# Will this change to a Trainium2 kernel pass its check?

The kernel runs 3 model parts in a row (loftr, citri, dsdec) on the 8 cores of one Trainium2 chip. It is written with Tile and Bass and kept as a source tree under src/, which a build step joins into one file. The check builds it, runs it in the instruction-level simulator with the race detector on, and compares the outputs with a reference. The source before the change passes.

## The change

~~~diff
--- a/src/citri/conv.py
+++ b/src/citri/conv.py
@@ -2,8 +2,8 @@
 from src.common.ops import OP, spread
 from src.common.gemm import product
 BANKS = (0, 1, 7)
-def diagonals(k, n, blocks):
-    k.nc.gpsimd.wait_ge(k.act, n.act)
+def diagonals(k, n, act, blocks):
+    k.nc.gpsimd.wait_ge(k.act, act)
     for b in blocks:
         taps = k.a.vc2[:, 0:88].rearrange("p (j b) -> p j b", b=8)[:, :, b]
         k.nc.gpsimd.affine_select(out=k.a.diag[:, b], in_=spread(taps, 2, 128), compare_op=OP.is_equal, fill=0.0, base=0,
--- a/src/citri/load.py
+++ b/src/citri/load.py
@@ -11,8 +11,7 @@
     consts.rows(k.nc.sync, k.small.citri, k.a.vr2b, [k.ins["citri_" + v] for v in ("g_a0", "b_a0", "b_up0", "b_down0", "b_sq0", "b_ex0", "ls0")])
 def taps(k, n):
     k.nc.tensor.wait_ge(k.small.taps, 16)
-    k.nc.tensor.wait_ge(k.dve, n.dve)
-    return consts.turn(k, n, k.a.vr2, 88, 7, k.a.vc2[:, 0:88])
+    return consts.turn(k, n, k.a.vr2, 88, 0, k.a.vc2[:, 0:88])
 def columns(k, n, bank):
     k.nc.tensor.wait_ge(k.small.citri, 112)
     n = consts.turn(k, n, k.a.vr2b, 49, bank, k.a.vc2[:, 88:137])
--- a/src/loftr/load.py
+++ b/src/loftr/load.py
@@ -1,7 +1,7 @@
 import concourse.bass as bass
 from src.citri import load as citri
 from src.common import consts, stream
-from src.loftr.plan import WQ
+from src.loftr.plan import WO, WQ
 def weights(k, *names):
     tiles = dict(w_k=k.a.wk, w_v=k.a.wv, w_q=k.a.wq, w_o=k.a.wo, w_mup=k.a.wmup, w_mdown=k.a.wmdown)
     return [(tiles[name][:], k.ins["loftr_" + name].rearrange("(b p) c -> p b c", p=128), ()) for name in names]
@@ -18,7 +18,7 @@
     consts.edges(k, sp, pid)
     consts.rows(sp, k.small.loftr, a.vr1b, [ins["loftr_" + v] for v in ("g_m", "b_m", "b_mup", "b_mdown")])
     sp.wait_ge(k.small.values, 32)
-    stream.run(k, WQ, weights(k, "w_q"))
+    stream.run(k, WO, weights(k, "w_o"))
     consts.rows(act, k.small.gains, a.vr1, [ins["loftr_g_a"], ins["loftr_b_a"]])
     act.preload_act_table_set("natural_log_exp_and_others")
     act.wait_ge(k.dve, 2)
@@ -28,7 +28,10 @@
     bias(act, k.small.loftr, 2, "b_q")
     bias(act, k.small.loftr, 3, "b_o")
     citri.vectors(k)
+def queries(k):
+    ((out, src, _),) = weights(k, "w_q")
+    k.nc.scalar.dma_start(out=out, in_=src).then_inc(k.ring[WQ], 16)
 def columns(k, n):
     k.nc.tensor.wait_ge(k.small.loftr, 96)
-    return consts.turn(k, n, k.a.vr1b, 20, 3, k.a.vc1[:, 8:28])
+    return consts.turn(k, n, k.a.vr1b, 20, 7, k.a.vc1[:, 8:28])
 
--- a/src/loftr/oproj.py
+++ b/src/loftr/oproj.py
@@ -13,11 +13,11 @@
         ins = add(k, b, a.brow[:, 3, c], a.e0[:])
     ins.then_inc(k.pe, 1)
     return n._replace(pe=n.pe + 1)
-def run(k, n):
+def run(k, n, dve):
     nc, a = k.nc, k.a
     stream.wait(nc.tensor, k, WO)
     for h in range(2):
-        nc.tensor.wait_ge(k.dve, n.dve - 1 + h)
+        nc.tensor.wait_ge(k.dve, dve - 1 + h)
         for b in range(4):
             for i in (2 * h, 2 * h + 1):
                 ins = add(k, b, a.wo[:, i, b * 128:b * 128 + 128], a.mixT[:, i, :], stop=i == 3)
--- a/src/loftr/plan.py
+++ b/src/loftr/plan.py
@@ -1,8 +1,8 @@
 WQ, WO, WMUP, WMDOWN = 0, 1, 3, 8
 STATE = (
-    "ident ones5 ones10 ones11 e0 eps edge x vr1 vr1b brow vc1 xh st1 mv1 rs1 hT neg ek kk vv qT sn sd wk wv wq vr2 vr2b "
+    "ident ones5 ones10 ones11 e0 eps edge x vr1 brow vc1 xh st1 mv1 rs1 hT neg ek kk vv qT sn sd wk wv wq wo vr2 vr2b vr1b "
 )
 DENSE = (
-    "ident eps edge vr2 vr2b gl lat0 lat1 lat2 lat3 latT0 latT1 latT2 wuk wq3 sall sn sd qT neg mixT brow wo x1b ones5 mu1 c1 c1q rs2 h2 gb1 vc1 wmup hid1 wmdown y0c y0o "
+    "ident eps e0 x edge vr1b vr2 vr2b gl lat0 lat1 lat2 lat3 latT0 latT1 latT2 wuk wq3 sall sn sd qT neg mixT brow wo x1b ones5 mu1 c1 c1q rs2 h2 gb1 vc1 wmup hid1 wmdown y0c y0o "
 )
 
--- a/src/schedule.py
+++ b/src/schedule.py
@@ -28,6 +28,7 @@
         n = r = norm.rows(k, n, 0, s.act)
         consts.warm(k, 3, 24)
         n, ready = norm.blocks(k, n, 0, r.pe, g.act)
+        load.queries(k)
         n = s = norm.stats(k, n, 1)
         n = p = kv.first(k, n, 0, ready)
         n = u = norm.rows(k, n, 1, s.act)
@@ -49,8 +50,6 @@
         kv.state(k, f, 0, k.mark.state)
         n = kv.state(k, n, 1, k.mark.state)
         n = query.project(k, n)
-        n = load.columns(k, n)
-        n = oproj.begin(k, n)
         n = consts.means(k, n)
         close(k, n, "state")
     return n
@@ -63,16 +62,18 @@
 def second(k, n):
     a = k.a
     with section(k, "dense", "4567", plan1.DENSE + plan2.DENSE, ("begun", 1, "h3 y0r"), ("norm3", 1, "wup", "0123")):
-        k.nc.sync.wait_ge(k.dve, n.dve)
-        n = mlp.bias(k, n)
-        wo, up, rest = load.weights(k, "w_o", "w_mup", "w_mdown")
-        stream.run(k, plan1.WO, [wo, load3.cache(k, 0), *stream.pieces(up), load3.cache(k, 1), *stream.pieces(rest)])
-        n = load2.taps(k, n)
-        n = conv.diagonals(k, n, range(8))
-        n = down.begin(k, n)
+        k.nc.sync.wait_ge(k.dve, n.dve - 3)
+        up, rest = load.weights(k, "w_mup", "w_mdown")
+        stream.run(k, plan3.LAT[0], [load3.cache(k, 0), *stream.pieces(up), load3.cache(k, 1), *stream.pieces(rest)])
         n = state.total(k, n)
         n = query.mix(k, n)
-        n = o = oproj.run(k, n)
+        m = n
+        n = oproj.begin(k, n)
+        n = load.columns(k, load2.taps(k, n))
+        n = conv.diagonals(k, n, n.act - 1, range(8))
+        n = down.begin(k, n)
+        n = o = oproj.run(k, n, m.dve)
+        n = mlp.bias(k, n)
         late = []
         def more(n):
             late.extend((n.pe, ((0, 7, n.act - 1, 0),)))
~~~

## Review

The diff moves load.columns and oproj.begin from the first section of src/schedule.py to the second, and load2.taps to a later place within the second. In what order do the sections of that file, as it stands, issue their calls?

~~~text
$ cat -n src/schedule.py | sed -n '1,80p'
1	from src.citri import conv, down, gate, pair, up
2	from src.citri import load as load2
3	from src.citri import norm as norm2
4	from src.citri import out as out2
5	from src.citri import plan as plan2
6	from src.common import consts, rows, stream
7	from src.common.kernel import START
8	from src.common.sections import close, section, solo
9	from src.dsdec import cache, context, final, latent, scores, vectors, weights
10	from src.dsdec import down as down3
11	from src.dsdec import load as load3
12	from src.dsdec import mlp as mlp3
13	from src.dsdec import oproj as oproj3
14	from src.dsdec import plan as plan3
15	from src.dsdec import query as query3
16	from src.loftr import kv, load, mlp, norm, oproj, out, query, state
17	from src.loftr import plan as plan1
18	def first(k):
19	    with section(k, "state", "01234567", plan1.STATE, ("state", 4, "ssend")):
20	        load.start(k)
21	        n = consts.fixed(k, START)
22	        n = kv.counts(k, state.blank(k, n))
23	        k.nc.tensor.wait_ge(k.dve, 1)
24	        consts.warm(k, 3, 38)
25	        n = g = norm.gains(k, n)
26	        consts.warm(k, 3, 8)
27	        n = s = norm.stats(k, n, 0)
28	        n = r = norm.rows(k, n, 0, s.act)
29	        consts.warm(k, 3, 24)
30	        n, ready = norm.blocks(k, n, 0, r.pe, g.act)
31	        n = s = norm.stats(k, n, 1)
32	        n = p = kv.first(k, n, 0, ready)
33	        n = u = norm.rows(k, n, 1, s.act)
34	        n = m = kv.low(k, n, 0, p.pe)
35	        n, ready = norm.blocks(k, n, 1, u.pe, g.act)
36	        n = e = kv.power(k, n, 0, m.dve)
37	        k.nc.tensor.wait_ge(k.pool, 3)
38	        n = p = kv.second(k, n, 0, ready)
39	        n = m = kv.low(k, n, 1, p.pe)
40	        n = kv.keys(k, n, 0, e.act)
41	        n = p = kv.first(k, n, 1)
42	        n = e = kv.power(k, n, 1, m.dve)
43	        n = kv.values(k, n, 0, p.pe)
44	        n = p = kv.second(k, n, 1)
45	        f = n
46	        n = kv.keys(k, n, 1, e.act)
47	        n = kv.values(k, n, 1, p.pe)
48	        consts.warm(k, 5, 4)
49	        kv.state(k, f, 0, k.mark.state)
50	        n = kv.state(k, n, 1, k.mark.state)
51	        n = query.project(k, n)
52	        n = load.columns(k, n)
53	        n = oproj.begin(k, n)
54	        n = consts.means(k, n)
55	        close(k, n, "state")
56	    return n
57	def between(k, b, bank):
58	    before = []
59	    def wait(n):
60	        before.append(n.pe)
61	        return cache.turned(k, n, b, (bank,))
62	    return wait, lambda n: cache.copied(k, n, b, (bank,), before[0], alone=True)
63	def second(k, n):
64	    a = k.a
65	    with section(k, "dense", "4567", plan1.DENSE + plan2.DENSE, ("begun", 1, "h3 y0r"), ("norm3", 1, "wup", "0123")):
66	        k.nc.sync.wait_ge(k.dve, n.dve)
67	        n = mlp.bias(k, n)
68	        wo, up, rest = load.weights(k, "w_o", "w_mup", "w_mdown")
69	        stream.run(k, plan1.WO, [wo, load3.cache(k, 0), *stream.pieces(up), load3.cache(k, 1), *stream.pieces(rest)])
70	        n = load2.taps(k, n)
71	        n = conv.diagonals(k, n, range(8))
72	        n = down.begin(k, n)
73	        n = state.total(k, n)
74	        n = query.mix(k, n)
75	        n = o = oproj.run(k, n)
76	        late = []
77	        def more(n):
78	            late.extend((n.pe, ((0, 7, n.act - 1, 0),)))
79	            return cache.turned(k, n, 1, late[1])
80	        n = mlp.norm(k, n, *between(k, 0, (3, 4, 0, 0)), more)
~~~

The lines gave the order: section "state" ends with load.columns, oproj.begin and consts.means at lines 52-54, and section "dense" takes over; what n.dve - 3 reaches is not shown. The diff drops the tensor wait on k.dve in taps of src/citri/load.py and sets bank 0 in consts.turn. What does that file wait for around taps, and what feeds k.small.taps?

~~~text
$ cat -n src/citri/load.py | sed -n '1,40p'
1	from src.common import consts
2	def up(k):
3	    w = k.ins["citri_w_up0"].rearrange("(b p) c -> p b c", p=128)
4	    return [(k.a.wup[:, 4 * i:4 * i + 4, :], w[:, 4 * i:4 * i + 4, :], ()) for i in range(2)]
5	def second(k, o):
6	    return [(k.a.wdown[:], k.ins["citri_w_down0"].rearrange("(b p) c -> p b c", p=128), ((k.pe, o),)),
7	            (k.a.wsq[:], k.ins["citri_w_sq0"].rearrange("(b p) c -> p b c", p=128), ())]
8	def excite(k):
9	    return k.a.wex[:], k.ins["citri_w_ex0"][:, :], ()
10	def vectors(k):
11	    consts.rows(k.nc.sync, k.small.citri, k.a.vr2b, [k.ins["citri_" + v] for v in ("g_a0", "b_a0", "b_up0", "b_down0", "b_sq0", "b_ex0", "ls0")])
12	def taps(k, n):
13	    k.nc.tensor.wait_ge(k.small.taps, 16)
14	    k.nc.tensor.wait_ge(k.dve, n.dve)
15	    return consts.turn(k, n, k.a.vr2, 88, 7, k.a.vc2[:, 0:88])
16	def columns(k, n, bank):
17	    k.nc.tensor.wait_ge(k.small.citri, 112)
18	    n = consts.turn(k, n, k.a.vr2b, 49, bank, k.a.vc2[:, 88:137])
19	    k.nc.scalar.wait_ge(k.act, n.act)
20	    k.nc.scalar.mul(k.a.gl[:, 0, :], k.a.vc2[:, 129:137], 0.5).then_inc(k.act, 1)
21	    return n._replace(act=n.act + 1)
~~~

The lines showed taps waiting for k.small.taps and for k.dve at n.dve before consts.turn on bank 7; what feeds k.small.taps is not in them and stays open. Following consts.turn, consts.means, consts.edges and consts.rows from the diff: which PSUM bank, engine and waits does turn use, and what does means write?

~~~text
$ cat -n src/common/consts.py | sed -n '1,75p'
1	import math
2	import concourse.bass as bass
3	import numpy as np
4	from src.common import transposes
5	from src.common.ops import AF, OP
6	from src.loftr.config import EPS, EPS_MIX, NP, ROWS, SMALL
7	def fixed(k, n):
8	    nc, a = k.nc, k.a
9	    for t, v in ((a.ones5[:], 1 / 512), (a.brow[:], 0.0), (a.e0[:], 0.0)):
10	        nc.vector.memset(t, v).then_inc(k.dve, 1)
11	    nc.vector.wait_ge(k.dve, n.dve + 3)
12	    for t, v in ((a.e0[0:1, :], 1.0), *((a.eps[:, i:i + 1], v) for i, v in enumerate((EPS, EPS_MIX, EPS_MIX * SMALL, math.log(SMALL))))):
13	        nc.vector.memset(t, v).then_inc(k.dve, 1)
14	    nc.gpsimd.memset(a.ident[:], 0.0).then_inc(k.pool, 1)
15	    nc.gpsimd.wait_ge(k.pool, n.pool + 1)
16	    nc.gpsimd.affine_select(out=a.ident[:], in_=a.ident[:], compare_op=OP.not_equal, fill=1.0, base=0, pattern=[[-1, 128]], channel_multiplier=1).then_inc(k.pool, 1)
17	    nc.gpsimd.memset(a.hT[:, :, NP:], 0.0).then_inc(k.pool, 1)
18	    return n._replace(dve=n.dve + 8, pool=n.pool + 3)
19	def means(k, n):
20	    for t, v in ((k.a.ones10[:], 1 / 1024), (k.a.ones11[:], 1 / 2048)):
21	        k.nc.vector.memset(t, v).then_inc(k.dve, 1)
22	    return n._replace(dve=n.dve + 2)
23	def warm(k, bank, count):
24	    for i in range(count):
25	        k.nc.tensor.matmul(k.a.f32(bank)[:, 0:128], k.a.ones5[:], k.a.ones5[:], start=True, stop=True)
26	def edges(k, engine, pid):
27	    table = np.ones((8, 128, 4), np.float32)
28	    own = np.zeros(256, np.float32)
29	    for first, count, before, after in ROWS:
30	        own[first + before:first + count - after] = 1
31	    table[:, :, 0] = own[:128]
32	    table[:, :64, 1] = table[:, 64:, 1] = own[128:192]
33	    table[0, :, 2] = 0
34	    table[7, :, 3] = 0
35	    masks = k.nc.inline_tensor(table, name="masks")
36	    engine.dma_start(out=k.a.edge[:], in_=masks[bass.ds(pid, 1), :, :].rearrange("o p f -> (o p) f")).then_inc(k.small.edge, 16)
37	def rows(engine, sem, tile, vectors):
38	    at = 0
39	    for v in vectors:
40	        flat = v.rearrange("(r c) -> r c", c=128) if len(v.shape) == 1 else v.rearrange("j (b c) -> (j b) c", c=128)
41	        engine.dma_start(out=tile[at:at + flat.shape[0], :], in_=flat).then_inc(sem, 16)
42	        at += flat.shape[0]
43	def turn(k, n, rows, count, bank, out):
44	    nc, a = k.nc, k.a
45	    transposes.turn(k, bank, ((rows[0:count, :], 0),)).then_inc(k.pe, 1)
46	    nc.scalar.wait_ge(k.pe, n.pe + 1)
47	    nc.scalar.activation(out=out, in_=a.bf(bank)[:, 0:count], func=AF.Copy).then_inc(k.act, 1)
48	    return n._replace(pe=n.pe + 1, act=n.act + 1)
~~~

consts.turn puts a transpose into the given bank on k.pe with no wait of its own, then an nc.scalar copy at lines 45-47; consts.means writes ones10 and ones11 with two k.dve increments. In the diff oproj.begin now runs after the mix with turn on banks 0 and 7 after it; which banks does src/loftr/oproj.py accumulate into, and does bank 0 hold an open sum then?

~~~text
$ cat -n src/loftr/oproj.py | sed -n '1,50p'
1	from src.common import stream
2	from src.loftr.config import NP, TILES
3	from src.loftr.plan import WO
4	def add(k, b, w, x, start=False, stop=False, cols=slice(0, NP)):
5	    at = (b % 2) * NP
6	    return k.nc.tensor.matmul(k.a.f32(5 + b // 2)[:, at + cols.start:at + cols.stop], w, x, start=start, stop=stop, skip_group_check=True)
7	def begin(k, n):
8	    a = k.a
9	    for b in range(4):
10	        c = slice(b * 128, b * 128 + 128)
11	        for t, (first, m) in enumerate(TILES):
12	            add(k, b, a.x[:m, t, c], a.ident[:m, :m], start=b % 2 == 0 and t == 0, cols=slice(first, first + m))
13	        ins = add(k, b, a.brow[:, 3, c], a.e0[:])
14	    ins.then_inc(k.pe, 1)
15	    return n._replace(pe=n.pe + 1)
16	def run(k, n):
17	    nc, a = k.nc, k.a
18	    stream.wait(nc.tensor, k, WO)
19	    for h in range(2):
20	        nc.tensor.wait_ge(k.dve, n.dve - 1 + h)
21	        for b in range(4):
22	            for i in (2 * h, 2 * h + 1):
23	                ins = add(k, b, a.wo[:, i, b * 128:b * 128 + 128], a.mixT[:, i, :], stop=i == 3)
24	            if h and b % 2:
25	                ins.then_inc(k.pe, 1)
26	    return n._replace(pe=n.pe + 2)
~~~

oproj.add accumulates in banks 5 and 6 at line 6, so the turn banks 0 and 7 hold no part of that sum. The open hazards are bank 0, which taps now writes after query.mix without its k.dve wait, bank 7, and oproj.begin's writes to banks 5 and 6. Which banks does query.mix from src/schedule.py line 74 use, and who reads them last?

~~~text
$ cat -n src/loftr/query.py | sed -n '1,60p'
1	from src.common import stream
2	from src.common.ops import AF, OP
3	from src.loftr.config import NP, SMALL
4	from src.loftr.plan import WQ
5	from src.common.gemm import block, product
6	QUERIES = (4, 7)
7	def project(k, n):
8	    nc, a = k.nc, k.a
9	    stream.wait(nc.tensor, k, WQ)
10	    nc.tensor.wait_ge(k.small.loftr, 96)
11	    for h in range(2):
12	        for b in (2 * h, 2 * h + 1):
13	            out = a.f32(QUERIES[h])[:, (b % 2) * NP:(b % 2) * NP + NP]
14	            ins = product(k, out, [(block(a.brow, 2, b), a.e0[:])] + [(block(a.wq, i, b), a.hT[:, i, 0:NP]) for i in range(4)])
15	        ins.then_inc(k.pe, 1)
16	    for h in range(2):
17	        nc.vector.wait_ge(k.pe, n.pe + h + 1)
18	        nc.vector.tensor_scalar(a.neg[:, h, 0:2 * NP], a.f32(QUERIES[h])[:, 0:2 * NP], 0.0, None, OP.min).then_inc(k.dve, 1)
19	    for h in range(2):
20	        ek = a.ek[:, h, 0:2 * NP]
21	        nc.scalar.wait_ge(k.dve, n.dve + h + 1)
22	        nc.scalar.activation(out=ek, in_=a.neg[:, h, 0:2 * NP], func=AF.Exp).then_inc(k.act, 1)
23	        nc.vector.wait_ge(k.act, n.act + h + 1)
24	        out = a.qT[:, 2 * h:2 * h + 2, :].rearrange("p b c -> p (b c)")
25	        nc.vector.scalar_tensor_tensor(out, a.f32(QUERIES[h])[:, 0:2 * NP], 0.0, ek, OP.max, OP.add).then_inc(k.dve, 1)
26	    return n._replace(pe=n.pe + 2, act=n.act + 2, dve=n.dve + 4)
27	def mix(k, n):
28	    nc, a = k.nc, k.a
29	    for h in range(2):
30	        for i, (w, bank) in enumerate(((a.sd, 3), (a.sn, 1))):
31	            if h == 0:
32	                nc.tensor.wait_ge(k.act, n.act - 1 + i)
33	                nc.tensor.wait_ge(k.dve, n.dve - 1 + i)
34	            for g in (2 * h, 2 * h + 1):
35	                ins = nc.tensor.matmul(a.f32(bank + h)[:, (g % 2) * NP:(g % 2) * NP + NP], w[:, g, :], a.qT[:, g, :], start=True, stop=True)
36	            ins.then_inc(k.pe, 1)
37	        den = a.neg[:, h, 0:2 * NP]
38	        nc.scalar.wait_ge(k.pe, n.pe + 2 * h + 1)
39	        nc.scalar.activation(out=den, in_=a.f32(3 + h)[:, 0:2 * NP], func=AF.Ln, scale=SMALL, bias=a.eps[:, 2:3]).then_inc(k.act, 1)
40	        nc.scalar.wait_ge(k.act, n.act + 2 * h + 1)
41	        nc.scalar.activation(out=den, in_=den, func=AF.Exp, scale=-1.0, bias=a.eps[:, 3:4]).then_inc(k.act, 1)
42	        nc.vector.wait_ge(k.pe, n.pe + 2 * h + 2)
43	        nc.vector.wait_ge(k.act, n.act + 2 * h + 2)
44	        nc.vector.tensor_tensor(a.mixT[:, 2 * h:2 * h + 2, :].rearrange("p b c -> p (b c)"), a.f32(1 + h)[:, 0:2 * NP], den, OP.mult).then_inc(k.dve, 1)
45	    return n._replace(pe=n.pe + 4, act=n.act + 4, dve=n.dve + 2)
~~~

query.mix uses banks 3 and 4 at lines 30, 35 and 39 and banks 1 and 2 at lines 35 and 44, so not 0; bank 7 is read by nc.vector in project at line 25. The diff sends w_q on k.ring[WQ] by hand and starts stream.run at LAT[0]. How does src/common/stream.py index the ring, on which queue does it issue, and what do its waits expect?

~~~text
$ cat -n src/common/stream.py | sed -n '1,60p'
1	from src.common.kernel import RING
2	def run(k, first, loads):
3	    sp = k.nc.sync
4	    for i, (out, src, credits) in enumerate(loads, first):
5	        if i >= RING:
6	            sp.wait_ge(k.ring[i % RING], 16 * (i // RING))
7	        for sem, value in credits:
8	            sp.wait_ge(sem, value)
9	        sp.dma_start(out=out, in_=src).then_inc(k.ring[i % RING], 16)
10	PIECES = 4
11	def pieces(load):
12	    out, src, credits = load
13	    m = out.shape[1] // PIECES
14	    return [(out[:, i * m:i * m + m], src[:, i * m:i * m + m], () if i else credits) for i in range(PIECES)]
15	def landed(k, i):
16	    return k.ring[i % RING], 16 * (i // RING + 1)
17	def wait(engine, k, i, count=1):
18	    for j in range(count):
19	        engine.wait_ge(*landed(k, i + j))
20	def release(k):
21	    k.tc.no_sync_barrier()
22	    k.nc.gpsimd.nop().then_inc(k.go, 1)
23	    k.tc.no_sync_barrier()
24	def behind(k, i):
25	    k.nc.sync.wait_ge(k.go, i)
~~~

stream.run counts slots from first and adds 16 to k.ring[i % RING] on nc.sync; w_o by slot WO and w_q by slot WQ keep separate rings. Open: the sync wait lowered to n.dve - 3. How does section, used at line 65 of src/schedule.py, place its tiles, and what waits does it set at the boundary?

~~~text
$ cat -n src/common/sections.py | sed -n '1,70p'
1	CLOSERS = 4
2	def section(k, name, banks, names, *ready):
3	    done = {(getattr(k.fin, name), CLOSERS): k.a.pick(names, banks)} | {(getattr(k.mark, m), value): k.a.pick(*what) for m, value, *what in ready}
4	    return k.tc.tile_critical(name=name, done=done)
5	def solo(k, mark, *tensors):
6	    return k.tc.tile_critical(name=mark, done={(getattr(k.mark, mark), 1): list(tensors)})
7	def close(k, n, name):
8	    for engine, sem, count in ((k.nc.tensor, k.pe, n.pe), (k.nc.scalar, k.act, n.act), (k.nc.vector, k.dve, n.dve), (k.nc.gpsimd, k.pool, n.pool)):
9	        engine.wait_ge(sem, count)
10	        engine.nop().then_inc(getattr(k.fin, name), 1)
~~~

section declares its tiles in tile_critical with fin and mark semaphores and gives no offsets; close lets four engines signal fin after their own counts. Whether nc.sync waits at the boundary was not shown. Following the tiles of DENSE and STATE in the diff, where in src/ are wo, wmup, wmdown, lat0, vr1b, ek, ones10 and x given memory?

~~~text
$ grep -rnE '["'"'"'( ](wo|wmup|lat0|vr1b|vr2|ek|ones10|latT0|vc2)["'"'"' ,:=(]' src
src/citri/plan.py:3:    "ones10 vc2 diag wdown wsq vr3 vc3 csb cs turn ub mu2 c2 c2q rs3 pat qs qpad whose "
src/citri/plan.py:6:    "brow pat y0o gb2 h3 h3p hid2 vc2 wup wdown wsq ysb wgate latT3 vc3 wq3 wkv wex "
src/schedule.py:68:        wo, up, rest = load.weights(k, "w_o", "w_mup", "w_mdown")
src/common/arena.py:14:    ("ident", [128, 128], BF), ("ones5", [128, 128], BF), ("ones10", [128, 128], BF), ("ones11", [128, 128], BF),
src/common/arena.py:16:    ("vr1", [8, 128], BF), ("vr1b", [20, 128], BF), ("vc1", [128, 28], F32), ("vr2", [88, 128], BF), ("vr2b", [57, 128], BF), ("vc2", [128, 145], F32),
src/common/arena.py:22:    ("hT", [128, 4, 192], BF), ("neg", [128, 2, 512], F32), ("ek", [128, 2, 512], BF), ("kk", [128, 2, 512], BF), ("vv", [128, 2, 4, 129], BF),
src/common/arena.py:48:W1 = [("wk", [128, 4, 512], BF), ("wv", [128, 4, 512], BF), ("wq", [128, 4, 512], BF), ("wo", [128, 4, 512], BF)]
src/common/arena.py:51:W2 = [("wmup", [128, 4, 1024], BF), ("wmdown", [128, 8, 512], BF)]
src/loftr/query.py:20:        ek = a.ek[:, h, 0:2 * NP]
src/loftr/query.py:25:        nc.vector.scalar_tensor_tensor(out, a.f32(QUERIES[h])[:, 0:2 * NP], 0.0, ek, OP.max, OP.add).then_inc(k.dve, 1)
src/loftr/plan.py:3:    "ident ones5 ones10 ones11 e0 eps edge x vr1 vr1b brow vc1 xh st1 mv1 rs1 hT neg ek kk vv qT sn sd wk wv wq vr2 vr2b "
src/loftr/plan.py:6:    "ident eps edge vr2 vr2b gl lat0 lat1 lat2 lat3 latT0 latT1 latT2 wuk wq3 sall sn sd qT neg mixT brow wo x1b ones5 mu1 c1 c1q rs2 h2 gb1 vc1 wmup hid1 wmdown y0c y0o "
src/dsdec/plan.py:3:    "ident eps e2r sq sqb vc2 gl wex wuk x3f x3 x3q r3 r3c ones10 wq3 wkv qn qr turn wukT rot rotT lat4 lat5 latT4 latT5 wuv0 wdown hid2 precv yT y0o y1T "
src/dsdec/plan.py:6:    "ones5 ident eps qall qpad kvall latn lsq newg lrs vc3 krt turn latT0 latT1 latT2 latT3 latT4 latT5 rotT newT P smx sown snew dg PT whose pn PTn lat0 lat1 lat2 lat3 lat4 lat5 ctxT wuv0 wuv1 wuv2 "
~~~

The grep placed the declarations in src/common/arena.py: constants at 14-16, hT, neg and ek at 22, W1 with wq and wo at 48, W2 with wmup and wmdown at 51. The remaining question on bytes is which tiles share memory: how does src/common/arena.py lay lat0, wmup, wo, x, e0, vr1b and ek against each other?

~~~text
$ cat -n src/common/arena.py | sed -n '10,88p'
10	        out[name] = (base, shape, dtype)
11	        base += -(-size // 32) * 32
12	    return out, base
13	CONST = [
14	    ("ident", [128, 128], BF), ("ones5", [128, 128], BF), ("ones10", [128, 128], BF), ("ones11", [128, 128], BF),
15	    ("e0", [128, 184], BF), ("edge", [128, 4], F32), ("eps", [128, 4], F32), ("brow", [128, 4, 512], BF),
16	    ("vr1", [8, 128], BF), ("vr1b", [20, 128], BF), ("vc1", [128, 28], F32), ("vr2", [88, 128], BF), ("vr2b", [57, 128], BF), ("vc2", [128, 145], F32),
17	    ("vr3", [36, 128], BF), ("vc3", [128, 36], F32), ("turn", [64, 64], BF),
18	    ("whose", [96, 2, 6], BF), ("cs", [64, 2], F32), ("csb", [64, 2], BF),
19	]
20	ACT1 = [
21	    ("x", [128, 2, 512], BF), ("xh", [128, 2, 512], BF), ("st1", [128, 2, 6], F32), ("mv1", [128, 2, 2], F32), ("rs1", [128, 2], F32),
22	    ("hT", [128, 4, 192], BF), ("neg", [128, 2, 512], F32), ("ek", [128, 2, 512], BF), ("kk", [128, 2, 512], BF), ("vv", [128, 2, 4, 129], BF),
23	    ("ssend", [128, 4, 65], BF), ("sall", [128, 8, 260], BF), ("sn", [128, 4, 128], BF), ("sd", [128, 4, 128], BF),
24	    ("qT", [128, 4, 184], BF), ("mixT", [128, 4, 184], BF), ("x1b", [128, 4, 184], BF), ("c1", [128, 4, 184], BF), ("c1q", [128, 4, 184], BF),
25	    ("mu1", [128, 184], F32), ("rs2", [128, 184], F32), ("h2", [128, 4, 185], BF), ("gb1", [128, 8], F32), ("hid1", [128, 8, 184], BF),
26	]
27	KEEP = [("y0c", [128, 4, 184], BF), ("y0o", [128, 4, 128], BF), ("y0r", [128, 2, 512], BF)]
28	ACT2 = [
29	    ("ub", [128, 8, 128], BF), ("c2", [128, 8, 128], BF), ("c2q", [128, 8, 128], BF), ("mu2", [128, 128], F32), ("rs3", [128, 128], F32),
30	    ("h3", [128, 8, 129], BF), ("gb2", [128, 8], F32), ("h3p", [128, 8, 129], BF),
31	    ("hid2", [128, 8, 2, 132], BF), ("pat", [128, 14], BF), ("precv", [128, 8, 128], BF), ("yT", [128, 8, 128], BF), ("ysb", [128, 8], BF),
32	    ("e2s", [128, 121], BF), ("e2r", [128, 8, 121], BF), ("sq", [128, 4], F32), ("sqb", [128, 1], BF), ("gl", [128, 3, 8], F32),
33	    ("y1T", [128, 8, 128], BF), ("y1r", [128, 1024], BF),
34	]
35	ACT3 = [
36	    ("x3f", [128, 8, 48], F32), ("x3", [128, 8, 48], BF), ("x3q", [128, 8, 48], BF), ("r3", [128, 48], F32), ("r3c", [48, 1], F32),
37	    ("qn", [128, 2, 48], BF), ("qr", [64, 2, 48], BF), ("qs", [128, 8, 10, 6], BF), ("qall", [128, 8, 10, 6], BF), ("qpad", [128, 5, 6, 32], BF),
38	    ("kvs", [48, 72], BF), ("kvall", [6, 8, 72], BF), ("latn", [6, 512], BF), ("lsq", [128, 24], BF), ("newg", [128, 4, 6], F32), ("lrs", [128, 6], F32), ("krt", [64, 6], BF),
39	    ("newT", [128, 5, 6], BF), ("P", [96, 2, 512], BF), ("smx", [96, 2, 6], F32), ("sown", [96, 2, 3], F32), ("snew", [96, 2], F32), ("dg", [96, 2, 96], BF), ("PT", [128, 2, 4, 96], BF), ("pn", [96, 2, 6], BF), ("PTn", [6, 2, 96], BF), ("ctxT", [128, 4, 96], BF),
40	    ("y2T", [128, 16, 48], BF), *((f"y2r{q}", [48, 512], BF) for q in range(4)), ("rotT", [64, 6, 512], BF),
41	]
42	PSEND = [("psend", [128, 8, 128], BF)]
43	ACT3B = [
44	    ("mixs", [128, 16, 6], BF), ("mixall", [128, 8, 96], BF), ("os", [128, 2, 48], BF), ("oall", [128, 8, 96], BF),
45	    ("xn", [128, 16, 48], F32), ("xnq", [128, 16, 48], BF), ("xg2", [128, 16, 48], BF), ("r4", [128, 48], F32),
46	    ("gt", [128, 3, 48], F32), ("tt", [128, 3, 48], F32), ("ut", [128, 3, 48], F32), ("hid3", [128, 3, 48], BF), ("fs", [128, 96], BF),
47	]
48	W1 = [("wk", [128, 4, 512], BF), ("wv", [128, 4, 512], BF), ("wq", [128, 4, 512], BF), ("wo", [128, 4, 512], BF)]
49	W1B = [("wdown", [128, 8, 1024], BF)]
50	W1C = [("wupg", [128, 16, 384], BF)]
51	W2 = [("wmup", [128, 4, 1024], BF), ("wmdown", [128, 8, 512], BF)]
52	W2B = [("wgate", [128, 16, 384], BF), ("hidall", [128, 8, 144], BF), ("fall", [128, 8, 96], BF)]
53	W3 = [("wup", [128, 8, 1024], BF)]
54	W3B = [(f"wuv{b}", [128, 2048], BF) for b in range(4)]
55	W4 = [(f"latT{b}", [128, 4, 512], BF) for b in range(3)]
56	DIAG = [("diag", [128, 8, 11, 128], BF)]
57	DIAGB = [*((f"latT{b}", [128, 4, 512], BF) for b in range(3, 6)), ("wo3", [128, 16, 256], BF)]
58	LATE = [("wdown3", [128, 24, 256], BF)]
59	OWN = [("wq3", [128, 16, 384], BF), ("wsq", [128, 8, 128], BF), ("wex", [128, 1024], BF), *((f"lat{b}", [128, 4, 512], BF) for b in range(6)),
60	       ("rot", [128, 6, 4, 64], BF),
61	       ("wkv", [128, 16, 72], BF), ("wuk", [128, 4, 2, 128], BF), ("wukT", [128, 2, 512], BF)]
62	ROWS0 = [("yb", [128, 8, 512], BF), ("yc", [128, 2, 512], BF), ("ya", [128, 512], BF)]
63	def plan():
64	    spots, marks = {}, {}
65	    def put(mark, base, items, room=None):
66	        got, end = lay(base, *items)
67	        assert room is None or end <= base + room, (mark, end - base, room)
68	        spots.update(got)
69	        marks[mark] = end
70	        return end
71	    a = put("const", BASE, CONST)
72	    b = max(put("act1", a, ACT1), put("act3", a, ACT3))
73	    c = put("keep", b, KEEP)
74	    d = put("act2", c, ACT2)
75	    put("psend", spots["c2"][0], PSEND, 2048)
76	    put("act3b", c, ACT3B, 12832)
77	    e = put("w1", d, W1)
78	    put("w1b", d, W1B, e - d)
79	    put("w1c", d, W1C, e - d)
80	    f = put("w2", e, W2)
81	    put("w2b", e, W2B, f - e)
82	    h = put("w3", f, W3)
83	    put("w3b", f, W3B, h - f)
84	    f = put("w4", h, W4)
85	    g = put("diag", f, DIAG)
86	    put("diagb", f, DIAGB, g - f)
87	    put("own", g, OWN)
88	    put("late", g, LATE, 12288)
~~~

wmup, wmdown and lat0 lie in W2 and OWN, apart from W1 and ACT1 (lines 72-87), so the earlier DMA after n.dve - 3 overlays no ek or qT. Open: mlp.bias, now after oproj.run, and banks 0 and 7 after the turns. In the file of mlp.bias, what does it read, wait for and count, and which banks does mlp.norm write first?

~~~text
$ cat -n src/loftr/mlp.py | sed -n '1,60p'
1	from src.common import consts, norms, stream
2	from src.common.ops import AF, OP
3	from src.loftr.config import NP, VEC
4	from src.loftr.plan import WMDOWN, WMUP
5	from src.common.gemm import block, product
6	def norm(k, n, wait, filled, more):
7	    nc, a = k.nc, k.a
8	    half = [a.f32(5 + h)[:, 0:2 * NP].rearrange("p (b c) -> p b c", b=2) for h in range(2)]
9	    nc.vector.wait_ge(k.pe, n.pe - 1)
10	    nc.vector.tensor_copy(a.x1b[:, 0:2, :], half[0]).then_inc(k.dve, 1)
11	    nc.scalar.wait_ge(k.pe, n.pe)
12	    nc.scalar.copy(a.x1b[:, 2:4, :], half[1]).then_inc(k.act, 1)
13	    n = n._replace(act=n.act + 1, dve=n.dve + 1)
14	    consts.warm(k, 1, 6)
15	    nc.tensor.wait_ge(k.act, n.act)
16	    nc.tensor.wait_ge(k.dve, n.dve)
17	    n = norms.mean(k, n, a.ones5[:], 7, NP, [a.x1b[:, b, :] for b in range(4)], a.mu1[:])
18	    n = wait(n)
19	    n = norms.center(k, n, [(half[h], a.c1[:, 2 * h:2 * h + 2, :], a.mu1[:], 2) for h in range(2)],
20	                     [(a.c1[:, 2 * h:2 * h + 2, :], a.c1q[:, 2 * h:2 * h + 2, :], h + 1) for h in range(2)])
21	    n = filled(n)
22	    n = norms.deviation(k, n, a.ones5[:], 0, NP, [(a.c1q[:, b, :], n.act - 1 + b // 2) for b in range(4)], a.eps[:, 0:1], a.rs2[:])
23	    n = more(n)
24	    return norms.scale(k, n, n.act, a.c1, a.rs2[:], a.h2, NP, a.vc1, [VEC["g_m"] + b for b in range(4)])
25	def bias(k, n):
26	    k.nc.vector.wait_ge(k.act, n.act)
27	    k.nc.vector.tensor_copy(k.a.h2[:, :, NP:NP + 1], k.a.vc1[:, VEC["b_m"]:VEC["b_m"] + 4].unsqueeze(2)).then_inc(k.dve, 1)
28	    return n._replace(dve=n.dve + 1)
29	def up(k, n):
30	    nc, a = k.nc, k.a
31	    stream.wait(nc.tensor, k, WMUP, stream.PIECES)
32	    for o in range(8):
33	        out = a.f32(1 + o % 4)
34	        if o >= 4:
35	            nc.tensor.wait_ge(k.act, n.act + o - 3)
36	        product(k, out[:, 0:NP + 1], ((block(a.wmup, i, o), a.h2[:, i, :], *[(k.dve, n.dve - 3 + i)] * (o == 0)) for i in range(4))).then_inc(k.pe, 1)
37	        at = VEC["b_mup"] + o
38	        nc.vector.wait_ge(k.pe, n.pe + o + 1)
39	        nc.vector.tensor_tensor(a.gb1[:, o:o + 1], out[:, NP:NP + 1], a.vc1[:, at:at + 1], OP.add).then_inc(k.dve, 1)
40	        nc.scalar.wait_ge(k.dve, n.dve + o + 1)
41	        nc.scalar.activation(out=a.hid1[:, o, :], in_=out[:, 0:NP], func=AF.Gelu_apprx_tanh, bias=a.gb1[:, o:o + 1]).then_inc(k.act, 1)
42	    return n._replace(pe=n.pe + 8, act=n.act + 8, dve=n.dve + 8)
43	def down(k, n):
44	    nc, a = k.nc, k.a
45	    stream.wait(nc.tensor, k, WMDOWN, stream.PIECES)
46	    nc.scalar.preload_act_table_set("natural_log_exp_and_others")
47	    for o in range(4):
48	        at = (o % 2) * NP
49	        out = a.f32(5 + o // 2)[:, at:at + NP]
50	        ins = product(k, out, ((block(a.wmdown, i, o), a.hid1[:, i, :], *[(k.act, n.act - 7 + i)] * (o == 0)) for i in range(8)), start=False, shared=True)
51	        if o % 2:
52	            ins.then_inc(k.pe, 1)
53	    for o in range(4):
54	        src = a.f32(5 + o // 2)[:, (o % 2) * NP:(o % 2) * NP + NP]
55	        bias = a.vc1[:, VEC["b_mdown"] + o:VEC["b_mdown"] + o + 1]
56	        (nc.vector, nc.scalar)[o // 2].wait_ge(k.pe, n.pe + o // 2 + 1)
57	        if o < 2:
58	            nc.vector.tensor_scalar(a.y0c[:, o, :], src, bias, None, OP.add).then_inc(k.dve, 1)
59	        else:
60	            nc.scalar.activation(out=a.y0c[:, o, :], in_=src, func=AF.Identity, bias=bias).then_inc(k.act, 1)
~~~

mlp.norm waits for n.act and n.dve at lines 15-16 before norms.mean gets bank 7, and mlp.bias waits for n.act, which covers both turns. down.begin now follows the turns on banks 0 and 7, directly before oproj.run with m.dve. In src/citri/down.py, which file the import in src/schedule.py names, which engine and bank does begin use, and what does it count?

~~~text
$ cat -n src/citri/down.py | sed -n '1,40p'
1	from src.citri.config import NEXT, SUM, VEC
2	from src.citri.pair import HALF
3	from src.citri.plan import WDOWN
4	from src.common import stream
5	from src.common.gemm import block, product
6	from src.common.ops import AF, OP
7	W, BANK = 14, 5
8	def begin(k, n):
9	    a = k.a
10	    k.nc.gpsimd.memset(a.pat[:, 0:6], 1.0).then_inc(k.pool, 1)
11	    k.nc.gpsimd.memset(a.pat[:, 6:7], 128.0).then_inc(k.pool, 1)
12	    k.nc.gpsimd.memset(a.pat[:, 7:14], 0.0).then_inc(k.pool, 1)
13	    return n._replace(pool=n.pool + 3)
14	def bias(k):
15	    k.nc.sync.dma_start(out=k.a.brow[0:1, 0:2, :].rearrange("o i c -> o (i c)"), in_=k.ins["citri_b_down0"].rearrange("(o c) -> o c", o=1)).then_inc(k.small.bdown, 16)
16	def rows(k, n, act):
17	    nc, a = k.nc, k.a
18	    out = [a.f32(BANK)[:, o * W:o * W + W] for o in range(8)]
19	    def piece(i):
20	        nc.tensor.wait_ge(k.act, act + i + 1)
21	        for o in range(8):
22	            ins = nc.tensor.matmul(out[o], block(a.wdown, i, o), a.hid2[:, i, :, NEXT.start:SUM + 1:2], start=False, stop=i == 7, skip_group_check=True)
23	        return ins
24	    def between(o):
25	        if o == 0:
26	            stream.wait(nc.tensor, k, WDOWN)
27	            nc.tensor.wait_ge(k.small.bdown, 16)
28	            nc.tensor.wait_ge(k.act, act)
29	            for i in range(8):
30	                nc.tensor.matmul(out[i], a.brow[:, i // 4, i % 4 * 128:i % 4 * 128 + 128], a.pat[:], start=i == 0, stop=False, skip_group_check=True)
31	        elif o > 1:
32	            piece(o - 2)
33	        if o == 7:
34	            piece(6)
35	            piece(7).then_inc(k.pe, 1)
36	    return between
37	def partial(k, n, blocks, act):
38	    nc, a = k.nc, k.a
39	    for i, o in enumerate(blocks):
40	        out = a.f32(o % 4)[:, 0:128]
~~~

down.begin is three gpsimd memsets of pat on k.pool and uses no bank, so oproj.run and the turns share none with it. Open are the slot number LAT[0], the increment behind k.small.taps, and the order in which state.total makes sn and sd before query.mix. Which lines in src/ set LAT and RING, increment small.taps, touch sall, sn and sd, or name bank 0 or 7?

~~~text
$ grep -rnE 'small\.taps|LAT\b.*= |RING = |a\.sall|a\.s[nd]\b|(f32|bf)\((0|7)\)|def turned|load3\.cache|def total' src
src/citri/load.py:13:    k.nc.tensor.wait_ge(k.small.taps, 16)
src/schedule.py:69:        stream.run(k, plan1.WO, [wo, load3.cache(k, 0), *stream.pieces(up), load3.cache(k, 1), *stream.pieces(rest)])
src/schedule.py:86:        stream.run(k, plan2.WUP, [*load2.up(k), *(load3.cache(k, b) for b in range(2, 4))])
src/common/kernel.py:7:RING = 8
src/loftr/query.py:30:        for i, (w, bank) in enumerate(((a.sd, 3), (a.sn, 1))):
src/loftr/state.py:5:    k.nc.gpsimd.memset(k.a.sn[:], 0.0).then_inc(k.pool, 1)
src/loftr/state.py:6:    k.nc.gpsimd.memset(k.a.sd[:], 0.0).then_inc(k.pool, 1)
src/loftr/state.py:9:    exchange.broadcast(k.tc, (k.a.sall[:], k.a.ssend[:].rearrange("p g c -> p (g c)"), exchange.GATHER))
src/loftr/state.py:10:def total(k, n):
src/loftr/state.py:12:    out = a.f32(0)[:, 0:260]
src/loftr/state.py:13:    product(k, out, ((a.ident[:], a.sall[:, r, :]) for r in range(8))).then_inc(k.pe, 1)
src/loftr/state.py:17:    nc.scalar.activation(out=a.sd[0:64, :, 0:64], in_=p[0:64, :, 64:65].broadcast_to([64, 4, 64]), func=AF.Copy).then_inc(k.act, 1)
src/loftr/state.py:18:    nc.vector.tensor_copy(a.sd[64:128, :, 64:128], p[64:128, :, 0:1].broadcast_to([64, 4, 64])).then_inc(k.dve, 1)
src/loftr/state.py:19:    nc.scalar.activation(out=a.sn[0:64, :, 0:64], in_=p[0:64, :, 0:64], func=AF.Copy).then_inc(k.act, 1)
src/loftr/state.py:20:    nc.vector.tensor_copy(a.sn[64:128, :, 64:128], p[64:128, :, 1:65]).then_inc(k.dve, 1)
src/loftr/load.py:27:    consts.rows(act, k.small.taps, a.vr2, [ins["citri_taps0"]])
src/dsdec/latent.py:12:    nc.scalar.activation(out=a.lsq[:], in_=a.bf(0)[:, 0:24], func=AF.Square).then_inc(k.act, 1)
src/dsdec/latent.py:14:    lat = a.bf(0)[:, 0:24].rearrange("p (c b) -> p c b", c=4)
src/dsdec/latent.py:16:    nc.vector.tensor_copy(a.krt[:], a.bf(0)[0:64, 24:30]).then_inc(k.dve, 1)
src/dsdec/query.py:20:    product(k, a.f32(0)[0:48, 0:1], ((a.x3q[:, b, :], a.ones10[:, 0:1]) for b in range(8))).then_inc(k.pe, 1)
src/dsdec/query.py:22:    for i, (out, src, m) in enumerate(((a.r3[:], a.f32(5)[:, 0:48], 128), (a.r3c[:], a.f32(0)[0:48, 0:1], 48))):
src/dsdec/query.py:45:    nc.tensor.matmul(a.f32(0)[0:64, 0:96], a.turn[:], a.qr[:].rearrange("p h t -> p (h t)"), start=True, stop=True).then_inc(k.pe, 1)
src/dsdec/query.py:53:    nc.vector.tensor_copy(qs[0:64, 8:10], a.f32(0)[0:64, 0:96].rearrange("p (i s b) -> p i s b", i=2, s=8)).then_inc(mark, 1)
src/dsdec/final.py:10:def total(k, n):
src/dsdec/plan.py:1:LAT, WUK, WQ, ROT, WUV, WO, WGATE, WUP, WDOWN = (2, 7, 14, 15, 24, 25), 18, 19, 26, 27, 31, 32, 36, 40
src/dsdec/cache.py:12:def turned(k, n, first, banks):
~~~

LAT[0] is 2 and RING is 8 (src/dsdec/plan.py line 1, src/common/kernel.py line 7), src/loftr/load.py line 27 increments small.taps, and state.total writes bank 0 and reads it through scalar and vector copies. Those copies decide the lost wait in taps. Does the check confirm that query.mix covers them, and that the remaining moves are ordered?

## Verdict

1. The change moves both turns and oproj.begin behind query.mix, drops the k.dve wait in taps, loads w_o early and w_q on scalar, and lowers the sync wait by 3.
2. Heaviest risk: taps transposes into bank 0, where state.total sums (state.py 12-13) and copies sd and sn out (17-20). Before, bank 7 and a k.dve wait kept taps clear. Now query.mix makes tensor wait for n.act and n.dve (query.py 32-33) ahead of taps in tensor order; that likely covers the four counted copies, as lines 14-16 and 21 on were not read.
3. Bank 7: project's vector reads (query.py 18, 25) precede those counts. The scalar copy in turn precedes norms.mean through mlp.py 15.
4. oproj uses banks 5 and 6, mix 1 to 4. down.begin counts k.pool, turns k.pe and k.act and begin k.pe; m.dve, taken right behind query.mix, names the mixT writes.
5. diagonals at n.act - 1 is the taps copy; columns adds one. mlp.bias waits for n.act, after the vc1 copy.
6. Sync at n.dve - 3: wmup, wmdown and lat0 lie in W2 and OWN, apart from ACT1 and W1 (arena.py 72-87).
7. Ring: LAT[0] = 2, RING = 8. Slots 8 and 9 wait for 16 on rings 0 and 1 (stream.py 5-6), so w_q and w_o land first.
8. Unread: cache.turned, load3.cache, Tile's handling of the lists; weighed as small.

Forecast: passes.

## The check

~~~text
tile_stack_loftr_citri_dsdec.py: 49 modules, 1745 lines
Relative error of output 0 in the simulator: 2.717e-03
Relative error of output 1 in the simulator: 4.004e-03
Relative error of output 2 in the simulator: 4.572e-03
1 passed
~~~

## What the pass rests on

The check confirmed it: the changed kernel passed with three relative errors below 5e-3. Safety rests most on taps standing behind query.mix, whose waits cover the readers of bank 0. Lines 14-16 and 21 on of src/loftr/state.py are still unread; which waits and counts surround the four copies out of bank 0?

~~~text
$ cat -n src/loftr/state.py | sed -n '1,30p'
1	from src.common import exchange
2	from src.common.ops import AF
3	from src.common.gemm import product
4	def blank(k, n):
5	    k.nc.gpsimd.memset(k.a.sn[:], 0.0).then_inc(k.pool, 1)
6	    k.nc.gpsimd.memset(k.a.sd[:], 0.0).then_inc(k.pool, 1)
7	    return n._replace(pool=n.pool + 2)
8	def gather(k):
9	    exchange.broadcast(k.tc, (k.a.sall[:], k.a.ssend[:].rearrange("p g c -> p (g c)"), exchange.GATHER))
10	def total(k, n):
11	    nc, a = k.nc, k.a
12	    out = a.f32(0)[:, 0:260]
13	    product(k, out, ((a.ident[:], a.sall[:, r, :]) for r in range(8))).then_inc(k.pe, 1)
14	    p = out.rearrange("p (g c) -> p g c", g=4)
15	    nc.scalar.wait_ge(k.pe, n.pe + 1)
16	    nc.vector.wait_ge(k.pe, n.pe + 1)
17	    nc.scalar.activation(out=a.sd[0:64, :, 0:64], in_=p[0:64, :, 64:65].broadcast_to([64, 4, 64]), func=AF.Copy).then_inc(k.act, 1)
18	    nc.vector.tensor_copy(a.sd[64:128, :, 64:128], p[64:128, :, 0:1].broadcast_to([64, 4, 64])).then_inc(k.dve, 1)
19	    nc.scalar.activation(out=a.sn[0:64, :, 0:64], in_=p[0:64, :, 0:64], func=AF.Copy).then_inc(k.act, 1)
20	    nc.vector.tensor_copy(a.sn[64:128, :, 64:128], p[64:128, :, 1:65]).then_inc(k.dve, 1)
21	    return n._replace(pe=n.pe + 1, act=n.act + 2, dve=n.dve + 2)
~~~

In src/schedule.py as it now stands, do other statements stand between the lines of state.total, query.mix and load2.taps that would change meaning if taps were issued before the mix?

~~~text
$ cat -n src/schedule.py | sed -n '58,100p'
58	    def wait(n):
59	        before.append(n.pe)
60	        return cache.turned(k, n, b, (bank,))
61	    return wait, lambda n: cache.copied(k, n, b, (bank,), before[0], alone=True)
62	def second(k, n):
63	    a = k.a
64	    with section(k, "dense", "4567", plan1.DENSE + plan2.DENSE, ("begun", 1, "h3 y0r"), ("norm3", 1, "wup", "0123")):
65	        k.nc.sync.wait_ge(k.dve, n.dve - 3)
66	        up, rest = load.weights(k, "w_mup", "w_mdown")
67	        stream.run(k, plan3.LAT[0], [load3.cache(k, 0), *stream.pieces(up), load3.cache(k, 1), *stream.pieces(rest)])
68	        n = state.total(k, n)
69	        n = query.mix(k, n)
70	        m = n
71	        n = oproj.begin(k, n)
72	        n = load.columns(k, load2.taps(k, n))
73	        n = conv.diagonals(k, n, n.act - 1, range(8))
74	        n = down.begin(k, n)
75	        n = o = oproj.run(k, n, m.dve)
76	        n = mlp.bias(k, n)
77	        late = []
78	        def more(n):
79	            late.extend((n.pe, ((0, 7, n.act - 1, 0),)))
80	            return cache.turned(k, n, 1, late[1])
81	        n = mlp.norm(k, n, *between(k, 0, (3, 4, 0, 0)), more)
82	        n = mlp.up(k, n)
83	        n = cache.copied(k, n, 1, late[1], late[0], alone=True)
84	        vectors.vectors(k)
85	        n = vectors.turn(k, n)
86	        n = mlp.down(k, n)
87	        stream.run(k, plan2.WUP, [*load2.up(k), *(load3.cache(k, b) for b in range(2, 4))])
88	        stream.run(k, plan2.WDOWN, load2.second(k, o.pe))
89	        stream.run(k, plan3.WUK, [load3.keys(k), *load3.queries(k)])
90	        down.bias(k)
91	        n, ready = conv.edges(k, n)
92	        n = load2.columns(k, vectors.columns(k, n, 2), 3)
93	        n = conv.run(k, n, ready)
94	        c = n.pe
95	        n = norm2.bias(k, vectors.blank(k, n))
96	        k.nc.gpsimd.nop().then_inc(k.mark.begun, 1)
97	        pe, one, two = [], ((4, 6, n.act + 5, 0),), []
98	        def fill(i, n):
99	            pe.append(n.pe)
100	            if i == 0:
~~~

The lines showed that four copies read bank 0 on scalar and vector, each counted, behind one product; lines 68-72 of src/schedule.py have taps reach tensor after query.mix. Does issuing taps between state.total and query.mix, with no other change, let its transpose into bank 0 meet those four copies, and which check reports it?

The place of load2.taps behind query.mix is what guards bank 0. The waits at lines 32-33 of src/loftr/query.py hold tensor until the four copies of state.total (state.py 17-20) have read the sum. With taps directly behind state.total, tensor starts the transpose into bank 0 after the product without waiting for scalar or vector. The transpose of 88 rows overlaps the first columns of the sum, so the copies and the transpose are unordered: a data race is due.

~~~diff
--- a/src/schedule.py
+++ b/src/schedule.py
@@ -66,10 +66,11 @@
         up, rest = load.weights(k, "w_mup", "w_mdown")
         stream.run(k, plan3.LAT[0], [load3.cache(k, 0), *stream.pieces(up), load3.cache(k, 1), *stream.pieces(rest)])
         n = state.total(k, n)
+        n = load2.taps(k, n)
         n = query.mix(k, n)
         m = n
         n = oproj.begin(k, n)
-        n = load.columns(k, load2.taps(k, n))
+        n = load.columns(k, n)
         n = conv.diagonals(k, n, n.act - 1, range(8))
         n = down.begin(k, n)
         n = o = oproj.run(k, n, m.dve)
~~~

The check likely fails with RaceCondition on PSUM bank 0, between the tensor transpose in taps and a scalar or vector copy at src/loftr/state.py lines 17-20; the read check may report those bytes first.

~~~text
tile_stack_loftr_citri_dsdec.py: 49 modules, 1746 lines
E   concourse.bass_interp.WorkerRaceCondition: Worker process crashed during simulation: 1 (exit code 1), 3 (exit code 1), 4 (exit code 1), 5 (exit code 1), 6 (exit code 1), 7 (exit code 1), 8 (exit code 1)
E   Worker 1 raised bass_rust.PsumBankConflict: PSUM bank conflict (core 0): Activation READ(bank0) and the earlier PE WRITE(bank0) both use PSUM bank 0, partitions 0-31, and nothing orders them: the earlier instruction is PE instruction #150 and engine Activation is only synchronized with PE instructions through #149. Two engines may not access one 2048-byte PSUM bank within the same 32-partition quadrant at the same time, reads included and whether or not their bytes overlap (here partitions 0-127 on PE and 0-63 on Activation): the bank is one single-ported RAM per partition and the hardware does not arbitrate. On trn2 the NEFF runs to completion and NRT reports TRAINIUM_NC_ERROR_TYPE_PSUM_COLLISION (NRT_EXEC_COMPLETED_WITH_ERR, code 1004), a colliding read can return corrupted data and a colliding Activation or DVE write is mostly dropped; measured for every pairing of a PE write, an Activation read or write and a DVE read or write in one block, clean across quadrants and across banks. Order the two with a semaphore wait, or put them on different banks. (neuron-cc's scheduler fenc
E   Prior Instruction I-595 :  PE Matmult wait:S[small_taps]>=16 out=[dt.bfloat16@bank0_set:[[1024, 128], [1, 88]]] in=[dt.bfloat16@timed_kernel/ident_94_set:[[128, 88], [1, 88]], dt.bfloat16@timed_kernel/vr2_105_set:[[128, 88], [1, 128]]] start_tensor_calc=True stop_tensor_calc=True is_transpose=True tile_size=(128, 128) tile_position=(0, 0)  update:S[at_pe]++1 layer=timed_kernel
E   Current Instruction I-590 : ACT Activation wait:S[fin_state]>=4 out=[dt.bfloat16@timed_kernel/sd_127_set:[[512, 64], [128, 4], [1, 64]]] in=[dt.float32@bank0_set+64:[[512, 64], [65, 4], [0, 64]], 0, 1, 0] func=ActivationFunctionType.Copy  update:S[at_act]++1 layer=timed_kernel
E   Prior WRITE AP: PhysicalAccessPattern(ap=[[1024, 128], [1, 88]], offset=0, dtype=dt.bfloat16, dynamic_ap_info=None, memref='bank0', memsetref='bank0_set', shape_register=None, bass_ap=None)
E   Current READ AP: PhysicalAccessPattern(ap=[[512, 64], [65, 4], [0, 64]], offset=64, dtype=dt.float32, dynamic_ap_info=None, memref='bank0', memsetref='bank0_set', shape_register=None, bass_ap=None)
E   Prior Instruction Traceback:
E     File "test_sim_stack_loftr_citri_dsdec.py", line 1161, in test_tile_stack_loftr_citri_dsdec
E       _rtest()
E     File "test_sim_stack_loftr_citri_dsdec.py", line 867, in test_tile_stack_loftr_citri_dsdec
E       _ret = tile_stack_loftr_citri_dsdec_kernel(tc, ins, outs)
E     File "src/main.py:9, in tile_stack_loftr_citri_dsdec_kernel
E       schedule__run(common_kernel__Kernel(tc, ins, outs))
E     File "src/schedule.py:205, in schedule__run
E       n, *two = schedule__second(k, n)
E     File "src/schedule.py:69, in schedule__second
E       n = citri_load__taps(k, n)
E     File "src/citri/load.py:14, in citri_load__taps
E       return common_consts__turn(k, n, k.a.vr2, 88, 0, k.a.vc2[:, 0:88])
E     File "src/common/consts.py:45, in common_consts__turn
E       common_transposes__turn(k, bank, ((rows[0:count, :], 0),)).then_inc(k.pe, 1)
E     File "src/common/transposes.py:4, in common_transposes__turn
E       ins = k.nc.tensor.transpose(k.a.bf(bank)[0:m, at:at + n], src, k.a.ident[0:n, 0:n])
E   Current Instruction Traceback:
E     File "test_sim_stack_loftr_citri_dsdec.py", line 1161, in test_tile_stack_loftr_citri_dsdec
E       _rtest()
E     File "test_sim_stack_loftr_citri_dsdec.py", line 867, in test_tile_stack_loftr_citri_dsdec
E       _ret = tile_stack_loftr_citri_dsdec_kernel(tc, ins, outs)
E     File "src/main.py:9, in tile_stack_loftr_citri_dsdec_kernel
E       schedule__run(common_kernel__Kernel(tc, ins, outs))
E     File "src/schedule.py:205, in schedule__run
E       n, *two = schedule__second(k, n)
E     File "src/schedule.py:68, in schedule__second
E       n = loftr_state__total(k, n)
E     File "src/loftr/state.py:17, in loftr_state__total
E       nc.scalar.activation(out=a.sd[0:64, :, 0:64], in_=p[0:64, :, 64:65].broadcast_to([64, 4, 64]), func=common_ops__AF.Copy).then_inc(k.act, 1)
E   (The other workers' errors are in this exception's `raised`, and on stderr.)
1 failed
~~~

## Why

In the changed kernel, taps transposes into PSUM bank 0, where state.total has summed. Two scalar and two vector copies read that sum (src/loftr/state.py 17-20). query.mix makes tensor wait for their counts on k.act and k.dve (src/loftr/query.py 32-33), and taps follows on tensor; this version passed. With taps issued between state.total and query.mix, worker 1 raised PsumBankConflict: nothing ordered the scalar read of line 17 with the transpose. The runs do not isolate the dropped k.dve wait or the other moves.

The try argued from overlapping bytes; the message applies whether or not bytes overlap.

In these runs, bank 0 held where tensor's next write to it after the sum followed query.mix's waits, and failed where a transpose into it stood between the sum and those waits.

Read before the verdict: src/schedule.py:1-80, src/citri/load.py:1-40, src/common/consts.py:1-75, src/loftr/oproj.py:1-50, src/loftr/query.py:1-60, src/common/stream.py:1-60, src/common/sections.py:1-70, src/common/arena.py:10-88, src/loftr/mlp.py:1-60, src/citri/down.py:1-40.
